# Will this change to a Trainium2 kernel pass its check?

The kernel runs 3 model parts in a row (vith, minicpm2, bitnet) on the 8 cores of one Trainium2 chip. It is written with Tile and Bass and kept as a source tree under src/, which a build step joins into one file. The check builds it, runs it in the instruction-level simulator with the race detector on, and compares the outputs with a reference. The source before the change passes.

## The change

~~~diff
--- a/src/bitnet/plan.py
+++ b/src/bitnet/plan.py
@@ -20,10 +20,10 @@
     ("b_rot", (128, 128), BF16, "start", "m_mlp1"),
     ("b_x", (128, TILES, MINE), F32, "m_mlp1", "b_mlp"),
     ("b_h", (128, TILES, MINE), BF16, "m_mlp1", "b_mlp"),
-    ("b_hall", (128, CORES, TILES * MINE), BF16, "m_mlp1", "b_mlp"),
+    ("b_hall", (128, CORES, TILES * MINE), BF16, "m_c", "b_mlp"),
     ("b_ht", (128, TILES, SEQS), BF16, "m_mlp1", "b_mlp"),
     ("b_xtok", (MINE, WIDTH), BF16, "m_mlp1", "m_mlp1"),
-    ("b_xs", (SEQS, OUT_COLS), BF16, "m_mlp1", "b_mlp"),
+    ("b_xs", (SEQS, OUT_COLS), BF16, "m_c", "b_mlp"),
     ("b_x1s", (SEQS, OUT_COLS), F32, "m_mlp2", "end"),
     ("b_qkv", (SEQS, QKV), BF16, "m_mlp1", "m_mlp1"),
     ("b_mine", (MINE, CORES * QKV), BF16, "m_mlp1", "m_mlp1"),
@@ -41,11 +41,11 @@
     ("b_mall", (128, CORES, COLS), BF16, "m_mlp1", "m_mlp2"),
     ("b_mt", (128, HEADS, SEQS), BF16, "m_mlp2", "m_mlp2"),
     ("b_y", (SEQS, OUT_COLS), BF16, "m_mlp2", "m_mlp2"),
-    ("b_ymine", (MINE, WIDTH), BF16, "m_mlp2", "m_mlp2"),
+    ("b_ymine", (MINE, WIDTH), BF16, "m_mlp1", "m_mlp2"),
     ("b_relu", (SEQS, HIDDEN), F32, "b_mlp", "b_mlp"),
     ("b_hid", (SEQS, HIDDEN), BF16, "b_mlp", "b_mlp"),
     ("b_hidt", (HID, HID_TILES * SEQS), BF16, "b_mlp", "end"),
-    ("b_hidall", (HID, CORES, HID_TILES * SEQS), BF16, "b_mlp", "end"),
+    ("b_hidall", (HID, CORES, HID_TILES * SEQS), BF16, "m_mlp2", "end"),
     ("b_out", (SEQS, OUT_COLS), BF16, "b_mlp", "end"),
     ("b_outall", (SEQS, CORES, OUT_COLS), BF16, "b_mlp", "end"),
 ]
--- a/src/common/exchange.py
+++ b/src/common/exchange.py
@@ -1,9 +1,16 @@
+from contextlib import contextmanager
 from src.common.hw import CORES, GROUP
+SEMS = 48
+@contextmanager
+def opened(k, receivers):
+    outs = [(k.sb[r] if isinstance(r, str) else r)[:] for r in receivers]
+    with k.tc.collective(replica_groups=GROUP, shared_outs=outs, sems=SEMS) as k.cc:
+        k.slots = iter(k.cc.sems)
+        yield
 def _move(k, out, calls, how):
-    with k.tc.collective(replica_groups=GROUP, shared_outs=[out], sems=1) as cc:
-        (got,) = cc.sems
-        n = sum(cc.remote_dma_broadcast_einops(dst, src, remote_sem=got, **{how: pattern}) for dst, src, pattern in calls)
-        cc.wait_inc(got, n, acquire=[out])
+    got = next(k.slots)
+    n = sum(k.cc.remote_dma_broadcast_einops(dst, src, remote_sem=got, **{how: pattern}) for dst, src, pattern in calls)
+    k.cc.wait_inc(got, n, acquire=[out])
 def gather(k, out, mine):
     _move(k, out, [(out, mine, "R p f -> S p R f")], "repeat")
 def swap(k, out, parts):
--- a/src/main.py
+++ b/src/main.py
@@ -1,5 +1,5 @@
 from src.bitnet import plan as bitnet
-from src.common import consts, norm, vectors
+from src.common import consts, exchange, norm, vectors
 from src.common.arena import Arena
 from src.common.hw import BF16
 from src.common.kernel import Kernel
@@ -7,6 +7,7 @@
 from src.minicpm2 import plan as minicpm2
 from src.schedule import STAGES, run
 from src.vith import plan as vith
+RECEIVERS = ("v_hall", "v_rs", "m_hall", "m_rs", "b_hall", "b_mine", "b_mall", "b_ymine", "b_xs", "b_hidall", "b_outall")
 def input_shard_spec():
     return {**vith.SHARDS, **minicpm2.SHARDS, **bitnet.SHARDS}
 def tile_stack_vith_minicpm2_bitnet_kernel(tc, ins, outs):
@@ -14,6 +15,7 @@
     arena = Arena(nc, consts.ENTRIES + vectors.ENTRIES + norm.ENTRIES + vith.ENTRIES + minicpm2.ENTRIES + bitnet.ENTRIES, STAGES)
     k = Kernel(tc, ins, outs, arena)
     k.dram = {"v_out": nc.dram_tensor("v_out", [512, 1280], BF16), "m_out": nc.dram_tensor("m_out", [512, 1536], BF16)}
-    with tc.manual_schedule():
+    receivers = [name for name in arena.sb if name.startswith(RECEIVERS)]
+    with tc.manual_schedule(), exchange.opened(k, [*receivers, *k.dram.values()]):
         run(k, Stream(k, vith.LOADS + minicpm2.LOADS + bitnet.LOADS))
 
--- a/src/minicpm2/plan.py
+++ b/src/minicpm2/plan.py
@@ -38,12 +38,12 @@
     ENTRIES += [
         (f"m_x{_n}", (128, TILES, _w), F32, "m_ab", "b_mlp"),
         (f"m_h{_n}", (128, TILES, _w), BF16, "m_ab", _mlp),
-        (f"m_hall{_n}", (128, CORES, TILES * _w), BF16, "m_ab", _mlp),
+        (f"m_hall{_n}", (128, CORES, TILES * _w), BF16, "v_mlp", _mlp),
         (f"m_pt{_n}", (128, HEADS, max(PART_TILES[_n]) + 1, _p.count), BF16, _proj, _proj),
         (f"m_mix01{_n}", (128, _p.count), BF16, _proj, "m_c"),
         (f"m_mix2{_n}", (DIM, _p.count), BF16, _proj, "m_c"),
         (f"m_part{_n}", (128, CORES, TILES * _w), BF16, _proj, _mlp if _n != "c" else "b_mlp"),
-        (f"m_rs{_n}", (128, CORES, TILES * _w), BF16, _proj, _mlp if _n != "c" else "b_mlp"),
+        (f"m_rs{_n}", (128, CORES, TILES * _w), BF16, "m_ab" if _n == "c" else "v_mlp", _mlp if _n != "c" else "b_mlp"),
         (f"m_hid{_n}", (HID, HID_TILES, _p.count), BF16, _mlp, _mlp),
         (f"m_y{_n}", (128, TILES, _w), BF16, "m_mlp1", "end"),
         (f"m_ytok{_n}", (_w, WIDTH), BF16, "m_mlp1", "end"),
--- a/src/vith/plan.py
+++ b/src/vith/plan.py
@@ -36,10 +36,10 @@
         (f"v_pt{_n}", (128, HEADS, 4, _p.count), BF16, "v_attn", "v_attn"),
         (f"v_mix{_n}", (DIM, HEADS, _p.count), BF16, "v_attn", "v_attn"),
         (f"v_part{_n}", (128, CORES, TILES * _w), BF16, "v_attn", "v_mlp" if _p is V0 else "m_ab"),
-        (f"v_rs{_n}", (128, CORES, TILES * _w), BF16, "v_attn", "v_mlp" if _p is V0 else "m_ab"),
+        (f"v_rs{_n}", (128, CORES, TILES * _w), BF16, "start", "v_mlp" if _p is V0 else "m_ab"),
         (f"v_hid{_n}", (128, HID_TILES, _p.count), BF16, "v_mlp", "v_mlp"),
         (f"v_y{_n}", (128, TILES, _w), BF16, "v_mlp", "m_ab"),
-        (f"v_ytok{_n}", (_w, WIDTH), BF16, "v_mlp", "m_ab"),
+        (f"v_ytok{_n}", (_w, WIDTH), BF16, "v_mlp", "end"),
     ]
 def _rows(name, p=128):
     return lambda k: k.ins[name][:, :].rearrange("(t p) m -> p t m", p=p)
~~~

## Review

The change opens one collective around the whole schedule, with 48 semaphores, and several receivers' lifetimes now begin earlier. src/main.py imports the arena from src/common/arena.py. How does the arena place entries, and what does it use for the first and last stage?

~~~text
$ cat -n src/common/arena.py | sed -n '1,37p'
1	from concourse import mybir
2	from src.common.hw import BF16, F32
3	ALIGN = 64
4	SPARE = 1024
5	def bytes_of(shape, dtype):
6	    n = mybir.dt.size(dtype)
7	    for d in shape[1:]:
8	        n *= d
9	    return -(-n // ALIGN) * ALIGN
10	def lay(entries, stages, base, limit):
11	    spans = []
12	    for order, (name, shape, dtype, first, last) in enumerate(entries):
13	        a, b = stages.index(first), stages.index(last)
14	        assert a <= b, name
15	        spans.append((name, bytes_of(shape, dtype), a, b, order))
16	    placed, out = [], {}
17	    for name, size, a, b, _ in sorted(spans, key=lambda s: (-(s[3] - s[2]) * s[1], s[4])):
18	        at = base
19	        for lo, hi in sorted((lo, hi) for lo, hi, c, d in placed if not (d < a or b < c)):
20	            if lo - at >= size:
21	                break
22	            at = max(at, hi)
23	        assert at + size <= limit, f"{name}: no room for {size} bytes"
24	        placed.append((at, at + size, a, b))
25	        out[name] = at
26	    return out, max(hi for _, hi, _, _ in placed)
27	class Arena:
28	    def __init__(self, nc, entries, stages):
29	        base = -(-nc.sbuf_base // ALIGN) * ALIGN
30	        at, top = lay(entries, stages, base, nc.sbuf_usable_end - SPARE)
31	        print(f"SBUF plan: {top - base} bytes from {base} of {nc.sbuf_usable_end}")
32	        self.slab = nc.alloc_sbuf_tensor("arena", [128, (top - nc.sbuf_base) // 2], BF16)
33	        self.sb = {e[0]: nc.alloc_sbuf_tensor_at(e[0], list(e[1]), e[2], offset=at[e[0]]) for e in entries}
34	        self.name_of = {t.name: n for n, t in self.sb.items()}
35	        self.banks = [nc.alloc_psum_tensor(f"bank{i}", [128, 512], F32) for i in range(8)]
36	    def __getitem__(self, name):
37	        return self.sb[name]
~~~

The change rewrites src/common/exchange.py in part. Which functions call _move?

~~~text
$ cat -n src/common/exchange.py | sed -n '1,28p'
1	from src.common.hw import CORES, GROUP
2	def _move(k, out, calls, how):
3	    with k.tc.collective(replica_groups=GROUP, shared_outs=[out], sems=1) as cc:
4	        (got,) = cc.sems
5	        n = sum(cc.remote_dma_broadcast_einops(dst, src, remote_sem=got, **{how: pattern}) for dst, src, pattern in calls)
6	        cc.wait_inc(got, n, acquire=[out])
7	def gather(k, out, mine):
8	    _move(k, out, [(out, mine, "R p f -> S p R f")], "repeat")
9	def swap(k, out, parts):
10	    _move(k, out, [(out, parts, "R p S f -> S p R f")], "rearrange")
11	def rows_everywhere(k, out, rows, parts):
12	    calls, at = [], 0
13	    for part in parts:
14	        calls.append((out[part.cols, :], rows[at : at + part.width, :], "R p f -> S (R p) f"))
15	        at += part.width
16	    _move(k, out, calls, "repeat")
17	def sequences_to_owner(k, mine, qkv, q_cols):
18	    q_end = CORES * q_cols
19	    q = mine[:, 0:q_end].rearrange("a (r f) -> a r f", r=CORES)
20	    kv = mine[:, q_end:].rearrange("a (c r f) -> a c r f", c=2, r=CORES)
21	    _move(k, mine, [
22	        (q, qkv[:, 0:q_cols], "R (S a) f -> S a R f"),
23	        (kv, qkv[:, q_cols:].rearrange("n (c f) -> n c f", c=2), "R (S a) c f -> S a c R f"),
24	    ], "rearrange")
25	def rows_to_owner(k, mine, cols):
26	    _move(k, mine, [(mine.rearrange("a (r f) -> a r f", r=CORES), cols, "R (S a) f -> S a R f")], "rearrange")
27	def columns_to_owner(k, mine, rows):
28	    _move(k, mine, [(mine, rows, "R a (S f) -> S (R a) f")], "rearrange")
~~~

src/main.py imports STAGES and run from src/schedule.py, and the arena places entries by stage index. In what order do the stages and the exchanges run?

~~~text
$ cat -n src/schedule.py | sed -n '1,80p'
1	from src.bitnet import cache as b_cache, down as b_down, mix as b_mix, mlp as b_mlp, norms as b_norms, oproj as b_oproj, qkv as b_qkv, rope as b_rope, scores as b_scores, tables as b_tables
2	from src.common import consts, vectors
3	from src.common.parts import A, B, C, V0, V1
4	from src.common.section import weave
5	from src.minicpm2 import attention as m_attention, mlp as m_mlp, norms as m_norms, oproj as m_oproj, output as m_output, qkv as m_qkv, tables as m_tables
6	from src.vith import attention as v_attention, embed, mlp as v_mlp, norms as v_norms, oproj as v_oproj, output as v_output, qkv as v_qkv
7	STAGES = ["start", "v_qkv", "v_attn", "v_mlp", "m_ab", "m_c", "m_mlp1", "m_mlp2", "b_mlp", "end"]
8	def run(k, stream):
9	    embed.load(k)
10	    embed.load_vectors(k)
11	    vectors.load(k, k.nc.scalar)
12	    consts.build(k)
13	    m_tables.load(k, k.nc.scalar)
14	    m_tables.build(k)
15	    b_tables.load(k, k.nc.scalar)
16	    stream.issue("start")
17	    weave(k, "embed", embed.turn(k))
18	    vectors.turn(k, 3)
19	    for half in (V0, V1):
20	        weave(k, f"v_norm{half.name}", v_norms.first(k, half))
21	        v_norms.share(k, half)
22	    stream.issue("v_qkv")
23	    weave(k, "m_tables", m_tables.turn(k))
24	    weave(k, "b_tables", b_tables.build(k))
25	    for half in (V0, V1):
26	        weave(k, f"v_bias{half.name}", v_norms.add_bias(k, half, "vith_b_o"))
27	        weave(k, f"v_qkv{half.name}", v_qkv.run(k, half))
28	    stream.issue("v_attn")
29	    weave(k, "v_attn0", v_attention.run(k, V0))
30	    weave(k, "v_oproj0", v_oproj.run(k, V0))
31	    v_oproj.share(k, V0)
32	    weave(k, "v_attn1", v_attention.run(k, V1))
33	    weave(k, "v_oproj1", v_oproj.run(k, V1))
34	    v_oproj.share(k, V1)
35	    weave(k, "v_norm0", v_norms.second(k, V0))
36	    v_norms.share(k, V0)
37	    stream.issue("v_mlp")
38	    weave(k, "v_up0", v_mlp.up(k, V0))
39	    weave(k, "v_down0", v_mlp.down(k, V0), (v_norms.second(k, V1), 0, 2))
40	    v_norms.share(k, V1)
41	    v_oproj.share(k, V0)
42	    weave(k, "b_keys", b_cache.turns(k, [(lo, min(60, lo + 8), 4 + i % 4, i % 2 == 0) for i, lo in enumerate(range(0, 60, 8))]))
43	    weave(k, "v_up1", v_mlp.up(k, V1))
44	    weave(k, "v_down1", v_mlp.down(k, V1), (v_output.finish(k, V0), 0, 1))
45	    v_oproj.share(k, V1)
46	    for part in (A, B):
47	        weave(k, f"m_norm{part.name}", m_norms.first(k, part))
48	        m_norms.share(k, part)
49	    weave(k, "v_out0", v_output.turn(k, V0, (6, 7)))
50	    v_output.store(k, V0)
51	    for part in (A, B):
52	        weave(k, f"m_keep{part.name}", m_norms.keep_input(k, part))
53	        weave(k, f"m_qkv{part.name}", m_qkv.run(k, part))
54	        weave(k, f"m_attn{part.name}", m_attention.run(k, part))
55	        weave(k, f"m_oproj{part.name}", m_oproj.run(k, part))
56	        m_oproj.share(k, part)
57	        if part is A:
58	            weave(k, "v_fin1", v_output.finish(k, V1))
59	            weave(k, "m_normc", m_norms.first(k, C))
60	            m_norms.share(k, C)
61	            weave(k, "m_keepc", m_norms.keep_input(k, C))
62	            weave(k, "v_out1", v_output.turn(k, V1, (6, 7)))
63	            v_output.store(k, V1)
64	            v_output.to_dram(k)
65	    weave(k, "m_norm2a", m_norms.second(k, A))
66	    m_norms.share(k, A)
67	    stream.issue("m_c")
68	    weave(k, "m_qkvc", m_qkv.run(k, C))
69	    weave(k, "m_mlpa", m_mlp.gate_up(k, A))
70	    weave(k, "m_downa", m_mlp.down(k, A))
71	    m_oproj.share(k, A)
72	    weave(k, "m_attnc", m_attention.run(k, C))
73	    weave(k, "m_oprojc", m_oproj.run(k, C))
74	    m_oproj.share(k, C)
75	    stream.issue("m_mlp1")
76	    weave(k, "m_norm2b", m_norms.second(k, B))
77	    m_norms.share(k, B)
78	    weave(k, "m_fina", m_output.finish(k, A))
79	    weave(k, "b_norm1", b_norms.first(k))
80	    b_norms.share(k)
~~~

Lines 7 to 80 of src/schedule.py show the stage order and exchanges. The remaining exchanges and the output writes are still open: what do lines 81 to 116 hold?

~~~text
$ cat -n src/schedule.py | sed -n '81,116p'
81	    weave(k, "m_rowsa", m_output.turn(k, A, (6, 7)))
82	    weave(k, "b_keep", b_norms.keep_input(k))
83	    m_output.store(k, A)
84	    b_norms.slices(k)
85	    weave(k, "m_gateb", m_mlp.gate_up(k, B))
86	    weave(k, "b_qkv", b_qkv.run(k))
87	    b_qkv.share(k)
88	    weave(k, "m_downb", m_mlp.down(k, B))
89	    m_oproj.share(k, B)
90	    weave(k, "b_rope", b_rope.run(k))
91	    weave(k, "b_scores", b_scores.run(k))
92	    weave(k, "b_mix", b_mix.run(k))
93	    b_mix.share(k)
94	    stream.issue("m_mlp2")
95	    weave(k, "m_norm2c", m_norms.second(k, C))
96	    m_norms.share(k, C)
97	    weave(k, "b_oproj", b_oproj.run(k))
98	    b_oproj.share(k)
99	    weave(k, "m_gatec", m_mlp.gate_up(k, C))
100	    weave(k, "b_norm2", b_norms.second(k))
101	    b_norms.share(k)
102	    weave(k, "m_finb", m_output.finish(k, B))
103	    weave(k, "m_rowsb", m_output.turn(k, B, (6, 7)))
104	    m_output.store(k, B)
105	    weave(k, "m_downc", m_mlp.down(k, C))
106	    m_oproj.share(k, C)
107	    stream.issue("b_mlp")
108	    weave(k, "b_gate", b_mlp.gate(k))
109	    weave(k, "b_up", b_mlp.up(k))
110	    b_mlp.share(k)
111	    weave(k, "m_finc", m_output.finish(k, C))
112	    weave(k, "m_rowsc", m_output.turn(k, C, (6, 7)))
113	    m_output.store(k, C)
114	    m_output.to_dram(k)
115	    weave(k, "b_down", b_down.run(k))
116	    b_down.store(k)
~~~

src/common/exchange.py lines 7 to 28 name the exchange functions. Which calls in src/ use them, and which tile does each call receive into?

~~~text
$ grep -rnE 'exchange|collective|gather\(|swap\(|rows_everywhere|to_owner|\.slots|\.cc\b|manual_schedule' src
src/main.py:17:    with tc.manual_schedule():
src/minicpm2/output.py:1:from src.common import exchange, norm, residual, rows
src/minicpm2/output.py:9:    exchange.rows_everywhere(k, k.dram["m_out"][:, :], k.sb[f"m_ytok{part.name}"][:], (part,))
src/minicpm2/norms.py:1:from src.common import exchange, norm, residual
src/minicpm2/norms.py:9:    exchange.gather(k, k.sb[f"m_hall{part.name}"][:], k.sb[f"m_h{part.name}"][:].rearrange("p t n -> p (t n)"))
src/minicpm2/oproj.py:1:from src.common import exchange, partial
src/minicpm2/oproj.py:13:    exchange.swap(k, k.sb[f"m_rs{part.name}"][:], k.sb[f"m_part{part.name}"][:])
src/common/parts.py:9:        self.slots = slice(slot, slot + width)
src/common/exchange.py:3:    with k.tc.collective(replica_groups=GROUP, shared_outs=[out], sems=1) as cc:
src/common/exchange.py:7:def gather(k, out, mine):
src/common/exchange.py:9:def swap(k, out, parts):
src/common/exchange.py:11:def rows_everywhere(k, out, rows, parts):
src/common/exchange.py:17:def sequences_to_owner(k, mine, qkv, q_cols):
src/common/exchange.py:25:def rows_to_owner(k, mine, cols):
src/common/exchange.py:27:def columns_to_owner(k, mine, rows):
src/vith/output.py:1:from src.common import exchange, norm, residual, rows
src/vith/output.py:9:    exchange.rows_everywhere(k, k.dram["v_out"][:, :], k.sb[f"v_ytok{part.name}"][:], (A, B) if part is V0 else (C,))
src/vith/embed.py:9:        k.nc.sync.dma_start(k.sb["v_xtok"][part.slots, :], k.ins["vith_x"][bass.ds(pid * part.width + part.first, part.width), :])
src/vith/embed.py:33:        k.act.mark(nc.scalar.copy(k.sb[f"v_x{half.name}"][:], second[:, :, half.slots]))
src/vith/norms.py:1:from src.common import exchange, norm, residual
src/vith/norms.py:6:    exchange.gather(k, k.sb[f"v_hall{part.name}"][:], k.sb[f"v_h{part.name}"][:].rearrange("p t n -> p (t n)"))
src/vith/norms.py:8:    x, tag = k.sb["v_xperm"][:, :, part.slots], f"v{part.name}"
src/vith/oproj.py:1:from src.common import exchange, partial
src/vith/oproj.py:12:    exchange.swap(k, k.sb[f"v_rs{part.name}"][:], k.sb[f"v_part{part.name}"][:])
src/bitnet/down.py:2:from src.common import exchange
src/bitnet/down.py:19:    exchange.gather(k, sb["b_outall"][:], sb["b_out"][:])
src/bitnet/mix.py:3:from src.common import exchange
src/bitnet/mix.py:24:    exchange.gather(k, k.sb["b_mall"][:], k.sb["b_mix"][:].rearrange("p t n -> p (t n)"))
src/bitnet/mlp.py:3:from src.common import exchange
src/bitnet/mlp.py:36:    exchange.gather(k, k.sb["b_hidall"][:], k.sb["b_hidt"][:])
src/bitnet/qkv.py:3:from src.common import exchange
src/bitnet/qkv.py:19:    exchange.sequences_to_owner(k, k.sb["b_mine"][:], k.sb["b_qkv"][:], Q_COLS)
src/bitnet/norms.py:2:from src.common import exchange, norm
src/bitnet/norms.py:8:    exchange.gather(k, k.sb["b_hall"][:], k.sb["b_h"][:].rearrange("p t n -> p (t n)"))
src/bitnet/norms.py:22:    exchange.columns_to_owner(k, k.sb["b_xs"][:], k.sb["b_xtok"][:])
src/bitnet/oproj.py:3:from src.common import exchange
src/bitnet/oproj.py:20:    exchange.rows_to_owner(k, k.sb["b_ymine"][:], k.sb["b_y"][:])
~~~

The collective in src/common/exchange.py comes from the library. Where is collective, its shared_outs, sems and wait_inc defined in lib/concourse?

~~~text
$ grep -rnE 'def collective|shared_outs|def wait_inc|class .*Collective|def remote_dma_broadcast' lib/concourse
(library or docs, not printed)
~~~

The grep pointed to TileCollectiveContext at line 603 of lib/concourse/tile.py. What contract does the class state for shared outs and for reuse of a receive tile?

~~~text
$ cat -n lib/concourse/tile.py | sed -n '603,682p'
(library or docs, not printed)
~~~

With one entry, hazards are bytes of a receiver still used by a slow core, reuse of one receiver, the count of slots, and arena room. The stage order is at src/schedule.py line 7. Which entries does the bitnet plan place, and which share stages with b_hall, b_xs, b_ymine and b_hidall?

~~~text
$ cat -n src/bitnet/plan.py | sed -n '1,71p'
1	from src.bitnet.config import COLS, DIM, HALF, HEADS, HID, HIDDEN, HID_TILES, KV, KV_COLS, MINE, OUT_COLS, PAIRS, PAST, Q_COLS, QKV, SEQS, TILES, WIDTH
2	from src.common.hw import BF16, CORES, F32, MESH
3	from src.common.stream import Load
4	SHARDS = {
5	    **{f"bitnet_w_{n}": (None, MESH) for n in ("q", "k", "v", "o", "gate", "up", "down")},
6	    "bitnet_k_past": (MESH, None, None, None),
7	    "bitnet_v_past": (MESH, None, None, None),
8	}
9	ENTRIES = [
10	    ("b_kraw", (128, PAIRS, DIM), BF16, "v_attn", "v_mlp"),
11	    ("b_kt", (128, PAIRS, PAST), BF16, "v_attn", "m_mlp1"),
12	    ("b_v", (128, PAIRS, DIM), BF16, "m_c", "m_mlp1"),
13	    ("b_wqkv", (128, TILES, QKV), BF16, "m_c", "m_mlp1"),
14	    ("b_wo", (128, TILES, OUT_COLS), BF16, "m_mlp1", "m_mlp2"),
15	    ("b_wgate", (128, TILES, HIDDEN), BF16, "m_mlp2", "b_mlp"),
16	    ("b_wup", (128, TILES, HIDDEN), BF16, "m_mlp2", "b_mlp"),
17	    ("b_wdown", (HID, CORES * HID_TILES, OUT_COLS), BF16, "b_mlp", "end"),
18	    ("b_trig", (128, 2), BF16, "start", "v_qkv"),
19	    ("b_sgn", (128, 2), F32, "start", "v_qkv"),
20	    ("b_rot", (128, 128), BF16, "start", "m_mlp1"),
21	    ("b_x", (128, TILES, MINE), F32, "m_mlp1", "b_mlp"),
22	    ("b_h", (128, TILES, MINE), BF16, "m_mlp1", "b_mlp"),
23	    ("b_hall", (128, CORES, TILES * MINE), BF16, "m_mlp1", "b_mlp"),
24	    ("b_ht", (128, TILES, SEQS), BF16, "m_mlp1", "b_mlp"),
25	    ("b_xtok", (MINE, WIDTH), BF16, "m_mlp1", "m_mlp1"),
26	    ("b_xs", (SEQS, OUT_COLS), BF16, "m_mlp1", "b_mlp"),
27	    ("b_x1s", (SEQS, OUT_COLS), F32, "m_mlp2", "end"),
28	    ("b_qkv", (SEQS, QKV), BF16, "m_mlp1", "m_mlp1"),
29	    ("b_mine", (MINE, CORES * QKV), BF16, "m_mlp1", "m_mlp1"),
30	    ("b_t", (128, QKV * CORES // DIM, MINE), BF16, "m_mlp1", "m_mlp1"),
31	    ("b_q", (128, HEADS, MINE), BF16, "m_mlp1", "m_mlp1"),
32	    ("b_k", (128, KV, MINE), F32, "m_mlp1", "m_mlp1"),
33	    ("b_prod", (128, COLS), F32, "m_mlp1", "m_mlp1"),
34	    ("b_st", (128, COLS), F32, "m_mlp1", "m_mlp1"),
35	    ("b_p", (HALF, 2, PAST + 2), BF16, "m_mlp1", "m_mlp1"),
36	    ("b_stat", (HALF, 8), F32, "m_mlp1", "m_mlp1"),
37	    ("b_pt", (128, COLS), BF16, "m_mlp1", "m_mlp1"),
38	    ("b_pn", (1, COLS), BF16, "m_mlp1", "m_mlp1"),
39	    ("b_mnew", (128, COLS), F32, "m_mlp1", "m_mlp1"),
40	    ("b_mix", (128, HEADS, MINE), BF16, "m_mlp1", "m_mlp2"),
41	    ("b_mall", (128, CORES, COLS), BF16, "m_mlp1", "m_mlp2"),
42	    ("b_mt", (128, HEADS, SEQS), BF16, "m_mlp2", "m_mlp2"),
43	    ("b_y", (SEQS, OUT_COLS), BF16, "m_mlp2", "m_mlp2"),
44	    ("b_ymine", (MINE, WIDTH), BF16, "m_mlp2", "m_mlp2"),
45	    ("b_relu", (SEQS, HIDDEN), F32, "b_mlp", "b_mlp"),
46	    ("b_hid", (SEQS, HIDDEN), BF16, "b_mlp", "b_mlp"),
47	    ("b_hidt", (HID, HID_TILES * SEQS), BF16, "b_mlp", "end"),
48	    ("b_hidall", (HID, CORES, HID_TILES * SEQS), BF16, "b_mlp", "end"),
49	    ("b_out", (SEQS, OUT_COLS), BF16, "b_mlp", "end"),
50	    ("b_outall", (SEQS, CORES, OUT_COLS), BF16, "b_mlp", "end"),
51	]
52	def _tiles(name, p=128):
53	    return lambda k: k.ins[name][:, :].rearrange("(t p) m -> p t m", p=p)
54	def _part(lo, hi):
55	    return lambda t: t[:, :, lo:hi]
56	def _pairs(name, lo, hi):
57	    return lambda k: k.ins[name][:, :, :, :].rearrange("b h s e -> s (b h) e")[:, lo:hi, :]
58	def _third(lo):
59	    return lambda t: t[:, lo : lo + PAIRS // 3, :]
60	KV_END = Q_COLS + KV_COLS
61	LOADS = [
62	    *(Load("b_kraw", _pairs("bitnet_k_past", lo, lo + PAIRS // 3), "v_attn", _third(lo)) for lo in range(0, PAIRS, PAIRS // 3)),
63	    Load("b_wqkv", _tiles("bitnet_w_q"), "m_c", _part(0, Q_COLS)),
64	    Load("b_wqkv", _tiles("bitnet_w_k"), "m_c", _part(Q_COLS, KV_END)),
65	    Load("b_wqkv", _tiles("bitnet_w_v"), "m_c", _part(KV_END, QKV)),
66	    *(Load("b_v", _pairs("bitnet_v_past", lo, lo + PAIRS // 3), "m_c", _third(lo)) for lo in range(0, PAIRS, PAIRS // 3)),
67	    Load("b_wo", _tiles("bitnet_w_o"), "m_mlp1"),
68	    Load("b_wgate", _tiles("bitnet_w_gate"), "m_mlp2"),
69	    Load("b_wup", _tiles("bitnet_w_up"), "m_mlp2"),
70	    Load("b_wdown", _tiles("bitnet_w_down", HID), "b_mlp"),
71	]
~~~

The change also starts m_hall and m_rs earlier. Which entries does src/minicpm2/plan.py place, beside m_hall and m_rs?

~~~text
$ cat -n src/minicpm2/plan.py | sed -n '1,65p'
1	from src.common.hw import BF16, CORES, F32, MESH, TOKENS
2	from src.common.parts import THIRDS
3	from src.common.stream import Load
4	from src.minicpm2.config import DIM, HEADS, HID, HID_TILES, PART_TILES, TILES, WIDTH
5	SHARDS = {
6	    **{f"minicpm2_w_{n}": (None, MESH) for n in ("q", "k", "v", "gate", "up")},
7	    **{f"minicpm2_w_{n}": (MESH, None) for n in ("o", "down")},
8	}
9	PARTS = (HEADS + 2) * DIM
10	ENTRIES = [
11	    ("m_wqkv", (128, TILES, PARTS), BF16, "v_qkv", "m_c"),
12	    ("m_wo01", (128, WIDTH), BF16, "v_mlp", "m_c"),
13	    ("m_wo2", (64, WIDTH), BF16, "v_mlp", "m_c"),
14	    ("m_wgate", (128, TILES, HID * HID_TILES), BF16, "v_mlp", "m_mlp2"),
15	    ("m_wup", (128, TILES, HID * HID_TILES), BF16, "v_mlp", "m_mlp2"),
16	    ("m_wdown", (HID, HID_TILES, WIDTH), BF16, "v_mlp", "m_mlp2"),
17	    ("m_turn", (128, 128), BF16, "start", "m_c"),
18	    ("m_scale", (128, 2), F32, "start", "m_c"),
19	    ("m_trig", (128, 2, 4, 128), BF16, "start", "v_qkv"),
20	    ("m_cos", (128, TOKENS), BF16, "start", "m_c"),
21	    ("m_sin", (128, TOKENS), BF16, "start", "m_c"),
22	    ("m_raw", (128, 2, 256), BF16, "m_ab", "m_c"),
23	    ("m_t1", (128, 2, 256), F32, "m_ab", "m_c"),
24	    ("m_t2", (128, 2, 256), F32, "m_ab", "m_c"),
25	    ("m_vt", (DIM, TOKENS), BF16, "m_ab", "m_c"),
26	    ("m_q01", (128, TOKENS), BF16, "m_ab", "m_c"),
27	    ("m_kq", (128, TOKENS), BF16, "m_ab", "m_c"),
28	    ("m_k2", (128, TOKENS), BF16, "m_ab", "m_c"),
29	    ("m_v", (128, 5, DIM), BF16, "m_ab", "m_c"),
30	    ("m_p", (128, 3, TOKENS), BF16, "m_ab", "m_c"),
31	    ("m_stat", (128, 6, 4), F32, "m_ab", "m_c"),
32	    ("m_gate", (HID, 2, 256), F32, "m_c", "m_mlp2"),
33	]
34	_LIVES = {"a": ("m_ab", "m_c"), "b": ("m_ab", "m_mlp1"), "c": ("m_c", "m_mlp2")}
35	for _p in THIRDS:
36	    _n, _w = _p.name, _p.width
37	    _proj, _mlp = _LIVES[_n]
38	    ENTRIES += [
39	        (f"m_x{_n}", (128, TILES, _w), F32, "m_ab", "b_mlp"),
40	        (f"m_h{_n}", (128, TILES, _w), BF16, "m_ab", _mlp),
41	        (f"m_hall{_n}", (128, CORES, TILES * _w), BF16, "m_ab", _mlp),
42	        (f"m_pt{_n}", (128, HEADS, max(PART_TILES[_n]) + 1, _p.count), BF16, _proj, _proj),
43	        (f"m_mix01{_n}", (128, _p.count), BF16, _proj, "m_c"),
44	        (f"m_mix2{_n}", (DIM, _p.count), BF16, _proj, "m_c"),
45	        (f"m_part{_n}", (128, CORES, TILES * _w), BF16, _proj, _mlp if _n != "c" else "b_mlp"),
46	        (f"m_rs{_n}", (128, CORES, TILES * _w), BF16, _proj, _mlp if _n != "c" else "b_mlp"),
47	        (f"m_hid{_n}", (HID, HID_TILES, _p.count), BF16, _mlp, _mlp),
48	        (f"m_y{_n}", (128, TILES, _w), BF16, "m_mlp1", "end"),
49	        (f"m_ytok{_n}", (_w, WIDTH), BF16, "m_mlp1", "end"),
50	    ]
51	def _tiles(name, p=128, cols=slice(None)):
52	    return lambda k: k.ins[name][:, cols].rearrange("(t p) m -> p t m", p=p)
53	def _part(lo, hi):
54	    return lambda t: t[:, :, lo:hi]
55	LOADS = [
56	    Load("m_wqkv", _tiles("minicpm2_w_q", cols=slice(0, 128)), "v_qkv", _part(0, 128)),
57	    Load("m_wqkv", _tiles("minicpm2_w_k"), "v_qkv", _part(128, 192)),
58	    Load("m_wqkv", _tiles("minicpm2_w_q", cols=slice(128, 192)), "v_qkv", _part(192, 256)),
59	    Load("m_wqkv", _tiles("minicpm2_w_v"), "v_qkv", _part(256, 320)),
60	    Load("m_wo01", lambda k: k.ins["minicpm2_w_o"][0:128, :], "v_mlp"),
61	    Load("m_wo2", lambda k: k.ins["minicpm2_w_o"][128:192, :], "v_mlp"),
62	    Load("m_wgate", _tiles("minicpm2_w_gate"), "v_mlp"),
63	    Load("m_wup", _tiles("minicpm2_w_up"), "v_mlp"),
64	    Load("m_wdown", _tiles("minicpm2_w_down", HID), "v_mlp"),
65	]
~~~

The change also edits v_rs and v_ytok in the vith plan. Which entries does src/vith/plan.py place, and from which stage does v_hall live?

~~~text
$ cat -n src/vith/plan.py | sed -n '1,55p'
1	from src.common.hw import BF16, CORES, F32, MESH, OWN, TOKENS
2	from src.common.parts import HALVES, V0
3	from src.common.stream import Load
4	from src.vith.config import DIM, HEADS, HIDDEN, HID_TILES, MINE, TILES, WIDTH
5	SHARDS = {
6	    **{f"vith_w_{n}": (None, MESH) for n in ("q", "k", "v", "up")},
7	    **{f"vith_b_{n}": (MESH,) for n in ("q", "k", "v", "up")},
8	    "vith_w_o": (MESH, None),
9	    "vith_w_down": (MESH, None),
10	}
11	ENTRIES = [
12	    ("v_wq", (128, TILES, MINE), BF16, "start", "v_qkv"),
13	    ("v_wk", (128, TILES, MINE), BF16, "start", "v_qkv"),
14	    ("v_wv", (128, TILES, MINE), BF16, "start", "v_qkv"),
15	    ("v_wo", (DIM, HEADS, WIDTH), BF16, "start", "v_attn"),
16	    ("v_wup", (128, TILES, HIDDEN), BF16, "start", "v_mlp"),
17	    ("v_wdown", (128, HID_TILES, WIDTH), BF16, "start", "v_mlp"),
18	    ("v_ga", (128, TILES), BF16, "start", "start"),
19	    ("v_ba", (128, TILES), BF16, "start", "start"),
20	    ("v_xtok", (OWN, WIDTH), BF16, "start", "start"),
21	    ("v_xperm", (128, TILES, OWN), BF16, "start", "start"),
22	    ("v_q", (DIM, HEADS, TOKENS), BF16, "v_qkv", "v_attn"),
23	    ("v_k", (DIM, HEADS, TOKENS), BF16, "v_qkv", "v_attn"),
24	    ("v_vt", (DIM, HEADS, TOKENS), BF16, "v_qkv", "v_qkv"),
25	    ("v_v", (128, 4, MINE), BF16, "v_qkv", "v_attn"),
26	    ("v_p", (128, 3, TOKENS), BF16, "v_attn", "v_attn"),
27	    ("v_stat", (128, 8, 4), F32, "v_attn", "v_attn"),
28	]
29	for _p in HALVES:
30	    _n, _w = _p.name, _p.width
31	    ENTRIES += [
32	        (f"v_x{_n}", (128, TILES, _w), F32, "start", "m_ab"),
33	        (f"v_h{_n}", (128, TILES, _w), BF16, "start", "v_mlp"),
34	        (f"v_x16{_n}", (128, TILES, _w), BF16, "v_attn", "v_mlp"),
35	        (f"v_hall{_n}", (128, CORES, TILES * _w), BF16, "start", "v_mlp"),
36	        (f"v_pt{_n}", (128, HEADS, 4, _p.count), BF16, "v_attn", "v_attn"),
37	        (f"v_mix{_n}", (DIM, HEADS, _p.count), BF16, "v_attn", "v_attn"),
38	        (f"v_part{_n}", (128, CORES, TILES * _w), BF16, "v_attn", "v_mlp" if _p is V0 else "m_ab"),
39	        (f"v_rs{_n}", (128, CORES, TILES * _w), BF16, "v_attn", "v_mlp" if _p is V0 else "m_ab"),
40	        (f"v_hid{_n}", (128, HID_TILES, _p.count), BF16, "v_mlp", "v_mlp"),
41	        (f"v_y{_n}", (128, TILES, _w), BF16, "v_mlp", "m_ab"),
42	        (f"v_ytok{_n}", (_w, WIDTH), BF16, "v_mlp", "m_ab"),
43	    ]
44	def _rows(name, p=128):
45	    return lambda k: k.ins[name][:, :].rearrange("(t p) m -> p t m", p=p)
46	def _perm(name):
47	    return lambda k: k.ins[name][:, :].rearrange("(p t) m -> p t m", t=TILES)
48	LOADS = [
49	    Load("v_wv", _perm("vith_w_v"), "start"),
50	    Load("v_wq", _perm("vith_w_q"), "start"),
51	    Load("v_wk", _perm("vith_w_k"), "start"),
52	    Load("v_wo", _rows("vith_w_o", DIM), "v_qkv"),
53	    Load("v_wup", _rows("vith_w_up"), "v_qkv"),
54	    Load("v_wdown", _rows("vith_w_down"), "v_qkv"),
55	]
~~~

The plans show m_rsa ending at m_c and m_rsb at m_mlp1, while src/schedule.py finishes them at lines 78 and 102. Which code reads or writes the receivers and send sources?

~~~text
$ grep -rnE '_rs\{|_hall\{|_part\{|"b_hall"|"b_xs"|b_ymine|b_mine|b_mall|b_hidall|b_outall|_ytok|b_xtok' src
src/minicpm2/output.py:5:    yield from residual.add(k, k.sb[f"m_x{n}"][:], k.sb[f"m_rs{n}"][:], norm.BANK, scale=DAMP, copy16=k.sb[f"m_y{n}"][:], keep=False)
src/minicpm2/output.py:7:    yield from rows.turn(k, k.sb[f"m_ytok{part.name}"][:], k.sb[f"m_y{part.name}"][:], banks)
src/minicpm2/output.py:9:    exchange.rows_everywhere(k, k.dram["m_out"][:, :], k.sb[f"m_ytok{part.name}"][:], (part,))
src/minicpm2/mlp.py:9:    h = sb[f"m_hall{n}"][:].rearrange("p r (t n) -> p r t n", n=part.width)
src/minicpm2/mlp.py:27:    k.finish(pe=[*BANKS, "m_wgate", "m_wup", f"m_hall{n}"], act=[*BANKS, "m_gate"], dve=[*BANKS, "m_gate", f"m_hid{n}"])
src/minicpm2/mlp.py:31:        k, part, sb[f"m_part{n}"][:], range(lo, hi),
src/minicpm2/plan.py:41:        (f"m_hall{_n}", (128, CORES, TILES * _w), BF16, "m_ab", _mlp),
src/minicpm2/plan.py:45:        (f"m_part{_n}", (128, CORES, TILES * _w), BF16, _proj, _mlp if _n != "c" else "b_mlp"),
src/minicpm2/plan.py:46:        (f"m_rs{_n}", (128, CORES, TILES * _w), BF16, _proj, _mlp if _n != "c" else "b_mlp"),
src/minicpm2/plan.py:49:        (f"m_ytok{_n}", (_w, WIDTH), BF16, "m_mlp1", "end"),
src/minicpm2/qkv.py:6:    h = k.sb[f"m_hall{part.name}"][:].rearrange("p r (t n) -> p r t n", n=part.width)
src/minicpm2/qkv.py:60:        pe=[0, 1, 2, f"m_hall{part.name}", "m_wqkv", "m_turn", "m_raw", "m_kq", "m_vt", "swap", "ident"],
src/minicpm2/norms.py:9:    exchange.gather(k, k.sb[f"m_hall{part.name}"][:], k.sb[f"m_h{part.name}"][:].rearrange("p t n -> p (t n)"))
src/minicpm2/norms.py:23:    x_at, _ = yield from residual.add(k, x, sb[f"m_rs{n}"][:], norm.BANK, scale=DAMP)
src/minicpm2/oproj.py:8:        k, part, sb[f"m_part{n}"][:], range(TILES),
src/minicpm2/oproj.py:13:    exchange.swap(k, k.sb[f"m_rs{part.name}"][:], k.sb[f"m_part{part.name}"][:])
src/vith/output.py:5:    yield from residual.add(k, k.sb[f"v_x{n}"][:], k.sb[f"v_rs{n}"][:], norm.BANK, copy16=k.sb[f"v_y{n}"][:], keep=False)
src/vith/output.py:7:    yield from rows.turn(k, k.sb[f"v_ytok{part.name}"][:], k.sb[f"v_y{part.name}"][:], banks)
src/vith/output.py:9:    exchange.rows_everywhere(k, k.dram["v_out"][:, :], k.sb[f"v_ytok{part.name}"][:], (A, B) if part is V0 else (C,))
src/vith/mlp.py:10:    h = sb[f"v_hall{n}"][:].rearrange("p r (t n) -> p r t n", n=part.width)
src/vith/mlp.py:18:    k.finish(pe=[*BANKS, "v_wup", f"v_hall{n}"], act=[*BANKS, "vec", f"v_hid{n}"])
src/vith/mlp.py:22:        k, part, sb[f"v_part{n}"][:], range(lo, hi),
src/vith/plan.py:35:        (f"v_hall{_n}", (128, CORES, TILES * _w), BF16, "start", "v_mlp"),
src/vith/plan.py:38:        (f"v_part{_n}", (128, CORES, TILES * _w), BF16, "v_attn", "v_mlp" if _p is V0 else "m_ab"),
src/vith/plan.py:39:        (f"v_rs{_n}", (128, CORES, TILES * _w), BF16, "v_attn", "v_mlp" if _p is V0 else "m_ab"),
src/vith/plan.py:42:        (f"v_ytok{_n}", (_w, WIDTH), BF16, "v_mlp", "m_ab"),
src/vith/qkv.py:9:    h = sb[f"v_hall{part.name}"][:].rearrange("p r (t n) -> p r t n", n=part.width)
src/vith/qkv.py:32:        pe=[0, 1, 2, f"v_hall{part.name}", "v_wq", "v_wk", "v_wv", "v_vt", "ident"],
src/vith/norms.py:6:    exchange.gather(k, k.sb[f"v_hall{part.name}"][:], k.sb[f"v_h{part.name}"][:].rearrange("p t n -> p (t n)"))
src/vith/norms.py:20:    x_at, x16_at = yield from residual.add(k, x, sb[f"v_rs{n}"][:], norm.BANK, copy16=x16)
src/vith/oproj.py:7:        k, part, sb[f"v_part{n}"][:], range(TILES),
src/vith/oproj.py:12:    exchange.swap(k, k.sb[f"v_rs{part.name}"][:], k.sb[f"v_part{part.name}"][:])
src/bitnet/down.py:8:    hid = sb["b_hidall"][:].rearrange("p r (m n) -> p (r m) n", n=SEQS)
src/bitnet/down.py:15:    k.finish(pe=[BANK, "b_hidall", "b_wdown"], dve=[BANK, "b_x1s", "b_out"])
src/bitnet/down.py:19:    exchange.gather(k, sb["b_outall"][:], sb["b_out"][:])
src/bitnet/down.py:20:    k.nc.sync.dma_start(k.outs[2][:, :].rearrange("n (r f) -> n r f", r=CORES), sb["b_outall"][:])
src/bitnet/mix.py:24:    exchange.gather(k, k.sb["b_mall"][:], k.sb["b_mix"][:].rearrange("p t n -> p (t n)"))
src/bitnet/mlp.py:10:    ready = relayout.spread(k, sb["b_ht"][:], sb["b_hall"][:])
src/bitnet/mlp.py:18:    k.finish(pe=[GATE_BANK, "b_ht", "b_wgate"], dve=["b_ht", "b_hall"], act=[GATE_BANK, "b_ht", "b_hall", "b_relu"])
src/bitnet/mlp.py:36:    exchange.gather(k, k.sb["b_hidall"][:], k.sb["b_hidt"][:])
(64 lines in all)
~~~

The lines show m_output.finish reading m_rsa and m_rsb after the stage at which their entries end, so placement decides whether a later tenant overwrites them. In schedule.py lines 19 to 116 there are 33 exchanges, each taking one slot of 48. v_part1, whose DMA sends fill v_rs1, likely lies under b_hall; does m_norms.first for part C read a value made from v_rs1, so that later sends follow these reads?

~~~text
$ cat -n src/minicpm2/norms.py | sed -n '1,25p'
1	from src.common import exchange, norm, residual
2	from src.common.parts import home
3	from src.common.vectors import column
4	from src.minicpm2.config import DAMP, TILE_OF
5	def _input(k, part):
6	    half, slots = home(part)
7	    return k.sb[f"v_y{half.name}"][:, :, slots]
8	def share(k, part):
9	    exchange.gather(k, k.sb[f"m_hall{part.name}"][:], k.sb[f"m_h{part.name}"][:].rearrange("p t n -> p (t n)"))
10	def first(k, part):
11	    tag = f"m{part.name}"
12	    squared = yield from norm.squares(k, tag, _input(k, part), k.sb["vec"][:, column("minicpm2_g_a")], TILE_OF)
13	    yield from norm.scale(k, tag, k.sb[f"m_h{part.name}"][:], TILE_OF, squared)
14	def keep_input(k, part):
15	    x, y = k.sb[f"m_x{part.name}"], _input(k, part)
16	    k.act.mark(k.nc.scalar.copy(x[:, 0:10, :], y))
17	    k.act.mark(k.nc.scalar.copy(x[:, 10:12, :], y[:, 0:2, :]))
18	    k.finish(act=k.named(x[:], y))
19	    yield
20	def second(k, part):
21	    n, sb, tag = part.name, k.sb, f"m{part.name}"
22	    x = sb[f"m_x{n}"][:]
23	    x_at, _ = yield from residual.add(k, x, sb[f"m_rs{n}"][:], norm.BANK, scale=DAMP)
24	    squared = yield from norm.squares(k, tag, x, sb["vec"][:, column("minicpm2_g_m")], range(12), x_at)
25	    yield from norm.scale(k, tag, sb[f"m_h{n}"][:], range(12), squared)
~~~

src/minicpm2/norms.py lines 7 and 12 show m_norms.first reading v_y1, which src/vith/output.py line 5 makes from v_rs1, so later sends do follow v_rs1 arrivals. The arena's top and the slot bound remain unprinted. Does the changed kernel pass the check?

## Verdict

1. The change replaces an entry barrier for each exchange by one at the start, with a fresh slot per exchange and longer receiver lives.
2. Before, each ready signal kept peers from writing a receiver in use. Now only data exchanges in between do.
3. Reuse: v_rs0 is read by v_norm0 (schedule line 35), whose v_hall0 send is needed by v_up0 and v_down0 before the next v_rs0 send (line 41). v_rs1, m_rsa, m_rsb and m_rsc follow the same pattern; both v_hall and the three m_hall tiles are separated by an m_rs or v_rs exchange, and b_hall by b_mine, b_mall and b_ymine.
4. Shared bytes: several receivers now start a stage or more early. b_hall likely lies over v_part1, whose sends fill v_rs1; v_fin1 and m_normc consume v_rs1 before the m_hallc send, m_qkvc and the m_rsc send, all ahead of b_hall. v_ytok, a source with no such reader, now lives to end.
5. m_rsa and m_rsb are read after their entries end (lines 78, 102). Placement by arena.py lines 17 to 25 decides which tiles land there; likely harmless.
6. Slots: 33 exchanges take one each of 48. The ring bound was not seen; open, weighed low.
7. The heaviest risk is item 4, and it comes out ordered: passes.

Forecast: passes.

## The check

~~~text
tile_stack_vith_minicpm2_bitnet.py: 50 modules, 1522 lines
Relative error of output 0 in the simulator: 3.357e-03
Relative error of output 1 in the simulator: 3.805e-03
Relative error of output 2 in the simulator: 6.500e-03
1 passed
~~~

## What the pass rests on

The check passed, with errors of 3.357e-03, 3.805e-03 and 6.500e-03. b_hidall now begins at m_mlp2, which keeps it off tiles such as m_wdown that end there. What is given m_wdown in m_mlp.down, the work at line 105 of src/schedule.py?

~~~text
$ cat -n src/minicpm2/mlp.py | sed -n '5,34p'
5	from src.minicpm2.config import HID, HID_TILES, TILES
6	BANKS = (0, 1, 2)
7	def gate_up(k, part, lo=0, hi=HID_TILES):
8	    nc, sb, n = k.nc, k.sb, part.name
9	    h = sb[f"m_hall{n}"][:].rearrange("p r (t n) -> p r t n", n=part.width)
10	    jobs = [(m, w) for m in range(lo, hi) for w in ("m_wgate", "m_wup")]
11	    groups = [(HID, part.count, [(sb[w][:, t, m * HID : (m + 1) * HID], h[:, :, t, :]) for t in range(TILES)]) for m, w in jobs]
12	    gated, multiplied = {}, {}
13	    def take(g, ps, v):
14	        m, w = jobs[g]
15	        gate = sb["m_gate"][:, m % 2, 0 : part.count]
16	        if w == "m_wgate":
17	            wait(nc.scalar, k.pe, v)
18	            if m - 2 in multiplied:
19	                wait(nc.scalar, k.dve, multiplied[m - 2])
20	            gated[m] = k.act.mark(nc.scalar.activation(gate, ps, FN.Silu))
21	            return k.act, gated[m]
22	        wait(nc.vector, k.act, gated[m])
23	        wait(nc.vector, k.pe, v)
24	        multiplied[m] = k.dve.mark(nc.vector.tensor_tensor(sb[f"m_hid{n}"][:, m, :], gate, ps, op=ALU.mult))
25	        return k.dve, multiplied[m]
26	    yield from pipeline(k, groups, BANKS, take)
27	    k.finish(pe=[*BANKS, "m_wgate", "m_wup", f"m_hall{n}"], act=[*BANKS, "m_gate"], dve=[*BANKS, "m_gate", f"m_hid{n}"])
28	def down(k, part, lo=0, hi=TILES):
29	    sb, n = k.sb, part.name
30	    yield from partial.project(
31	        k, part, sb[f"m_part{n}"][:], range(lo, hi),
32	        lambda s, m: sb["m_wdown"][:, s, m * 128 : (m + 1) * 128], lambda s: sb[f"m_hid{n}"][:, s, :],
33	        HID_TILES, BANKS, ["m_wdown", f"m_hid{n}"],
34	    )
~~~

The other side is what must precede the b_hidall send on a fast core. Which tiles do b_mlp.gate, b_mlp.up and b_mlp.share use, and does any come from the last m_rsc exchange?

~~~text
$ cat -n src/bitnet/mlp.py | sed -n '1,36p'
1	from src.bitnet import product, relayout
2	from src.bitnet.config import HID, HIDDEN, HID_TILES, SEQS
3	from src.common import exchange
4	from src.common.hw import ALU, FN
5	from src.common.section import wait
6	GATE_BANK, UP_BANK, TURN_BANK = 4, 5, 6
7	def gate(k):
8	    nc, sb = k.nc, k.sb
9	    relu = sb["b_relu"][:]
10	    ready = relayout.spread(k, sb["b_ht"][:], sb["b_hall"][:])
11	    yield
12	    ps = k.bank(GATE_BANK, SEQS, HIDDEN)
13	    v = product.run(k, ps, sb["b_ht"], sb["b_wgate"], ready)
14	    wait(nc.scalar, k.pe, v)
15	    v = k.act.mark(nc.scalar.activation(relu, ps, FN.Relu))
16	    wait(nc.scalar, k.act, v)
17	    k.act.mark(nc.scalar.activation(relu, relu, FN.Square))
18	    k.finish(pe=[GATE_BANK, "b_ht", "b_wgate"], dve=["b_ht", "b_hall"], act=[GATE_BANK, "b_ht", "b_hall", "b_relu"])
19	    yield
20	def up(k):
21	    nc, sb = k.nc, k.sb
22	    ps = k.bank(UP_BANK, SEQS, HIDDEN)
23	    v = product.run(k, ps, sb["b_ht"], sb["b_wup"])
24	    wait(nc.vector, k.pe, v)
25	    v = k.dve.mark(nc.vector.tensor_tensor(sb["b_hid"][:], sb["b_relu"][:], ps, op=ALU.mult))
26	    turned = k.bank16(TURN_BANK, HID, HID_TILES * SEQS)
27	    yield
28	    wait(nc.tensor, k.dve, v)
29	    for m in range(HID_TILES):
30	        tr = nc.tensor.transpose(turned[:, m * SEQS : (m + 1) * SEQS], sb["b_hid"][:, m * HID : (m + 1) * HID], sb["ident"][0:SEQS, 0:SEQS])
31	    wait(nc.vector, k.pe, k.pe.mark(tr))
32	    k.dve.mark(nc.vector.tensor_copy(sb["b_hidt"][:], turned))
33	    k.finish(pe=[UP_BANK, TURN_BANK, "b_ht", "b_wup", "b_hid", "ident"], dve=[UP_BANK, TURN_BANK, "b_relu", "b_hid", "b_hidt"])
34	    yield
35	def share(k):
36	    exchange.gather(k, k.sb["b_hidall"][:], k.sb["b_hidt"][:])
~~~

partial.project is given m_wdown as an operand of m_mlp.down, and b_mlp lines 7 to 36 show no tile from the last m_rsc exchange before the b_hidall send. In the schedule both come after the b_hall gather of line 101, and no order between cores is seen for them. Does returning b_hidall to its old first stage open that overlap?

b_hidall begins at m_mlp2, which keeps it off tiles that end there. Begun at b_mlp, it likely lands on m_wdown, since arena.py lets entries that share no stage share bytes. The last exchange a fast core's data waits for is the second b_hall gather (schedule line 101); m_downc on a slow core comes later, at line 105, and no barrier now separates them. A peer's b_hidall send should then race with the slow core's reads of m_wdown: a data race.

~~~diff
--- a/src/bitnet/plan.py
+++ b/src/bitnet/plan.py
@@ -45,7 +45,7 @@
     ("b_relu", (SEQS, HIDDEN), F32, "b_mlp", "b_mlp"),
     ("b_hid", (SEQS, HIDDEN), BF16, "b_mlp", "b_mlp"),
     ("b_hidt", (HID, HID_TILES * SEQS), BF16, "b_mlp", "end"),
-    ("b_hidall", (HID, CORES, HID_TILES * SEQS), BF16, "m_mlp2", "end"),
+    ("b_hidall", (HID, CORES, HID_TILES * SEQS), BF16, "b_mlp", "end"),
     ("b_out", (SEQS, OUT_COLS), BF16, "b_mlp", "end"),
     ("b_outall", (SEQS, CORES, OUT_COLS), BF16, "b_mlp", "end"),
 ]
~~~

The build should succeed and the race detector should report a data race between a remote write of b_hidall and another core's matmul read of m_wdown in m_downc.

~~~text
tile_stack_vith_minicpm2_bitnet.py: 50 modules, 1522 lines
E   concourse.bass_interp.WorkerRaceCondition: Worker process crashed during simulation: 1 (exit code 1), 2 (exit code 1), 3 (exit code 1), 4 (exit code 1), 5 (exit code 1), 6 (exit code 1), 7 (exit code 1), 8 (exit code 1)
E   Worker 1 raised bass_rust.RaceCondition: Multi-core race on timed_kernel/b_hidall_252: prior op issued by core 0, current op issued by core 5 (detected on core 0)
E   WRITE(timed_kernel/b_hidall_252) without proper synchronization with prior op READ(timed_kernel/m_wdown_164) which is core 0 PE instruction #1726, but this WRITE is only synchronized with core 0 PE instructions through #1702.
E   Prior Instruction I-3705 :  PE Matmult out=[dt.float32@bank0_set:[[512, 128], [1, 256]]] in=[dt.bfloat16@timed_kernel/m_hidc_211_set+768:[[1024, 120], [1, 256]], dt.bfloat16@timed_kernel/m_wdown_164_set+4608:[[6144, 120], [1, 128]]] start_tensor_calc=False stop_tensor_calc=True tile_size=(128, 128) tile_position=(0, 0)  update:S[pe1]++1 layer=timed_kernel
E   Current Instruction I-3858 :  PL RemoteDMABroadcastHostgenTriggerAnt wait:S[DMAHOSTGEN2_88]>=128 out=[dt.bfloat16@timed_kernel/b_hidall_252_set:[[3072, 108], [1, 3072]]] in=[dt.bfloat16@timed_kernel/b_hidt_251_set:[[384, 108], [1, 384]]] contiguous_bytes=768 remote_sem=143 remote_sem_name=collective_30_88 local_sem_update=SyncUpdate(sync_type='semaphore', id=179, ant_name='DMAHOSTGEN1_88', update_mode='sem-add-imm', update_value=16, update_reg=None) src_stride_d=0 src_stride_i=262144 src_stride_j=0 dst_stride_s=768 dst_stride_i=262144 dst_stride_j=0 dim_i=108 dim_j=1 dst_shared=False cce=0 cce_dtype=0 replica_group_size=8 port_peer_only=False  layer=timed_kernel
E   Prior READ AP: PhysicalAccessPattern(ap=[[6144, 120], [1, 128]], offset=4608, dtype=dt.bfloat16, dynamic_ap_info=None, memref='timed_kernel/m_wdown_164', memsetref='timed_kernel/m_wdown_164_set', shape_register=None, bass_ap=None)
E   Current WRITE AP: PhysicalAccessPattern(ap=[[3072, 108], [1, 384]], offset=1920, dtype=dt.bfloat16, dynamic_ap_info=None, memref='timed_kernel/b_hidall_252', memsetref='timed_kernel/b_hidall_252_set', shape_register=None, bass_ap=None)
E   Shadow view of prior READ:1345
E   Shadow view of current WRITE:2323
E   Prior Instruction Traceback:
E     File "test_sim_stack_vith_minicpm2_bitnet.py", line 1161, in test_tile_stack_vith_minicpm2_bitnet
E       _rtest()
E     File "test_sim_stack_vith_minicpm2_bitnet.py", line 867, in test_tile_stack_vith_minicpm2_bitnet
E       _ret = tile_stack_vith_minicpm2_bitnet_kernel(tc, ins, outs)
E     File "src/main.py:20, in tile_stack_vith_minicpm2_bitnet_kernel
E       schedule__run(k, common_stream__Stream(k, vith_plan__LOADS + minicpm2_plan__LOADS + bitnet_plan__LOADS))
E     File "src/schedule.py:105, in schedule__run
E       common_section__weave(k, "m_downc", minicpm2_mlp__down(k, common_parts__C))
E     File "src/common/section.py:35, in common_section__weave
E       for i, _ in enumerate(main):
E     File "src/minicpm2/mlp.py:30, in minicpm2_mlp__down
E       yield from common_partial__project(
E     File "src/common/partial.py:11, in common_partial__project
E       yield from common_matmul__pipeline(k, groups, banks, take)
E     File "src/common/matmul.py:10, in common_matmul__pipeline
E       mm = pe.matmul(ps, lhsT=lhsT, rhs=rhs, start=s == 0, stop=s == len(steps) - 1)
E   Current Instruction Traceback:
E     File "test_sim_stack_vith_minicpm2_bitnet.py", line 1161, in test_tile_stack_vith_minicpm2_bitnet
E       _rtest()
E     File "test_sim_stack_vith_minicpm2_bitnet.py", line 867, in test_tile_stack_vith_minicpm2_bitnet
E       _ret = tile_stack_vith_minicpm2_bitnet_kernel(tc, ins, outs)
E     File "src/main.py:20, in tile_stack_vith_minicpm2_bitnet_kernel
E       schedule__run(k, common_stream__Stream(k, vith_plan__LOADS + minicpm2_plan__LOADS + bitnet_plan__LOADS))
E     File "src/schedule.py:110, in schedule__run
E       bitnet_mlp__share(k)
E     File "src/bitnet/mlp.py:36, in bitnet_mlp__share
E       common_exchange__gather(k, k.sb["b_hidall"][:], k.sb["b_hidt"][:])
E     File "src/common/exchange.py:15, in common_exchange__gather
E       common_exchange___move(k, out, [(out, mine, "R p f -> S p R f")], "repeat")
E     File "src/common/exchange.py:12, in common_exchange___move
...
E       trigger = self.tc.nc.gpsimd.remote_dma_broadcast_einops(
E     File "concourse/bass.py", line 830, in remote_dma_broadcast_einops
E   (The other workers' errors are in this exception's `raised`, and on stderr.)
1 failed
~~~

## Why

The change opens one collective around the whole schedule, where src/common/exchange.py had opened one per exchange, and starts several receivers earlier. With b_hidall from m_mlp2 in src/bitnet/plan.py, its life meets that of m_wdown, src/common/arena.py gives the two separate bytes, and the kernel passed. With b_hidall from b_mlp the run failed with RaceCondition: core 5's write of b_hidall (schedule line 110) was not ordered after core 0's matmul read of m_wdown in m_downc (line 105). The runs do not isolate the other lengthened lives, nor the reuse of one receiver. In these runs b_hidall begun at b_mlp passed with a collective per exchange and failed under the single collective, which held once b_hidall and m_wdown had a stage in common.

Read before the verdict: src/common/arena.py:1-37, src/common/exchange.py:1-28, src/schedule.py:1-80, src/schedule.py:81-116, lib/concourse/tile.py:603-682, src/bitnet/plan.py:1-71, src/minicpm2/plan.py:1-65, src/vith/plan.py:1-55, src/minicpm2/norms.py:1-25.
